# Will this change to a Trainium2 kernel pass its check?

The kernel runs 4 model parts in a row (deberta, vae, musicgen, opt350) on the 8 cores of one Trainium2 chip. It is written with Tile and Bass and kept as a source tree under src/, which a build step joins into one file. The check builds it, runs it in the instruction-level simulator with the race detector on, and compares the outputs with a reference. The source before the change passes.

## The change

~~~diff
--- a/src/deberta/attention.py
+++ b/src/deberta/attention.py
@@ -6,111 +6,143 @@
 LOWEST = -3.0e38
 UNITS = 5 * HEADS
 EARLY = 3
-V_AT = (0, 64, 192)
-def attend(k, d):
-    nc, arena = k.nc, k.arena
-    at = {name: {} for name in ("score", "top", "neg", "exp", "turn_a", "turn_b", "keep_a", "keep_b", "mix", "out")}
-    def score(u):
+STEPS = ("score", "top", "neg", "exp", "turn_a", "turn_b", "keep_a", "keep_b", "mix", "out", "turn_out", "send")
+class Attention:
+    def __init__(self, k, d, s):
+        self.k, self.d, self.nc, self.arena = k, d, k.nc, k.arena
+        self.pe, self.act, self.dve, self.pool = s.pe, s.act, s.dve, s.pool
+        self.window = s.dma["window"]
+        self.at = {name: {} for name in STEPS}
+    def scores(self, u):
+        return self.arena.bank(3 * (u % 2), 3)
+    def score(self, u):
         h, i = divmod(u, 5)
         p0 = 64 * (h % 2)
-        qT, kT = d.qT[h // 2][p0:p0 + 64, 128 * i:128 * i + 128], d.kT[h // 2][p0:p0 + 64, :]
+        qT, kT = self.d.qT[h // 2][p0:p0 + 64, 128 * i:128 * i + 128], self.d.kT[h // 2][p0:p0 + 64, :]
         if u > 1:
-            pe.after(dve, at["top"][u - 2])
+            self.pe.after(self.dve, self.at["top"][u - 2])
         if u > 5:
-            pe.after(dve, at["out"][u - 6])
-        ps = arena.bank(3 * (u % 2), 3)
+            self.pe.after(self.dve, self.at["out"][u - 6])
         for c0, c1 in ((0, 512), (512, 1024), (1024, 1280)):
-            mm = nc.tensor.matmul(ps[:, c0:c1], qT, kT[:, c0:c1], start=True, stop=True)
-        at["score"][u] = pe.up(mm)
-    def top(u):
+            mm = self.nc.tensor.matmul(self.scores(u)[:, c0:c1], qT, kT[:, c0:c1], start=True, stop=True)
+        self.at["score"][u] = self.pe.up(mm)
+    def top(self, u):
+        d, (h, i) = self.d, divmod(u, 5)
+        self.dve.after(self.pe, self.at["mix"][u - 4] if u > 3 else self.at["score"][u])
+        if u > 1:
+            self.dve.after(self.act, self.at["exp"][u - 2])
+        if u == 10:
+            self.dve.after(self.window)
+        win = d.win[h % 2][0][:] if i == 0 else d.win[h % 2][1][:, 1024 - 256 * i:1024 - 256 * i + TOKENS]
+        self.at["top"][u] = self.dve.up(self.nc.vector.tensor_tensor_reduce(
+            d.s[u % 2][:], self.scores(u)[:, 0:TOKENS], win, 1.0, LOWEST, ALU.add, ALU.max, d.small[:, u, 0:1]))
+    def negate(self, u):
+        small = self.d.small
+        self.pool.after(self.dve, self.at["top"][u])
+        self.at["neg"][u] = self.pool.up(self.nc.gpsimd.tensor_scalar(small[:, u, 1:2], small[:, u, 0:1], -1.0, None, ALU.mult))
+    def exp(self, u):
+        d = self.d
+        self.act.after(self.pool, self.at["neg"][u])
+        if u > 1:
+            self.act.after(self.pe, self.at["turn_b"][u - 2])
+        self.at["exp"][u] = self.act.up(self.nc.scalar.activation(
+            d.p[u % 2][:], d.s[u % 2][:], ACT.Exp, bias=d.small[:, u, 1:2], accum_out=d.small[:, u, 2:3]))
+    def turned(self, bank, n):
+        return self.arena.bank_bf(bank)[:, 0:128 * n].rearrange("p (a t) -> p a t", t=128)
+    def turn(self, u):
+        if u < UNITS:
+            self.pe.after(self.act, self.at["exp"][u])
+        if u > 0:
+            self.pe.after(self.dve, max(self.at["keep_a"].get(u - 1, 0), self.at["send"].get(u - 4, 0)))
+        if u < UNITS:
+            self.turn_blocks(u, "turn_a", self.turned(6, EARLY), 0)
+        if u >= 8:
+            self.turn_out(u - 3)
+        if u < UNITS:
+            if u > 0:
+                self.pe.after(self.act, self.at["keep_b"][u - 1])
+            self.turn_blocks(u, "turn_b", self.turned(7, 10 - EARLY), EARLY)
+    def turn_blocks(self, u, name, ps, first):
+        for r in range(ps.shape[1]):
+            block = self.d.p[u % 2][:, 128 * (first + r):128 * (first + r) + 128]
+            mm = self.nc.tensor.transpose(ps[:, r, :], block, self.k.consts.eye[:])
+        self.at[name][u] = self.pe.up(mm)
+    def turn_out(self, u):
         h, i = divmod(u, 5)
-        dve.after(pe, at["mix"][u - 4] if u > 3 else at["score"][u])
+        c0, p0 = (0, 0) if h == 1 else (128, 64)
+        self.pe.after(self.dve, self.at["out"][u])
+        ps = self.arena.bank_bf(6)[p0:128, 512:640]
+        self.at["turn_out"][u] = self.pe.up(self.nc.tensor.transpose(ps, self.d.mix[:, i, c0:c0 + 128 - p0], self.k.consts.eye[:]))
+    def keep_a(self, u):
+        self.dve.after(self.pe, self.at["turn_out"].get(u - 3, self.at["turn_a"][u]))
         if u > 1:
-            dve.after(act, at["exp"][u - 2])
-        if u == 10:
-            dve.after(window)
-        win = d.win[h % 2][0][:] if i == 0 else d.win[h % 2][1][:, 1024 - 256 * i:1024 - 256 * i + TOKENS]
-        at["top"][u] = dve.up(nc.vector.tensor_tensor_reduce(
-            d.s[u % 2][:], arena.bank(3 * (u % 2), 3)[:, 0:TOKENS], win, 1.0, LOWEST, ALU.add, ALU.max, d.small[:, u, 0:1]))
-    def negate(u):
-        pool.after(dve, at["top"][u])
-        at["neg"][u] = pool.up(nc.gpsimd.tensor_scalar(d.small[:, u, 1:2], d.small[:, u, 0:1], -1.0, None, ALU.mult))
-    def exp(u):
-        act.after(pool, at["neg"][u])
+            self.dve.after(self.pe, self.at["mix"][u - 2])
+        self.at["keep_a"][u] = self.dve.up(self.nc.vector.tensor_copy(self.d.pT[u % 2][:, 0:EARLY, :], self.turned(6, EARLY)))
+    def keep_b(self, u):
+        self.act.after(self.pe, self.at["turn_b"][u])
         if u > 1:
-            act.after(pe, at["turn_b"][u - 2])
-        at["exp"][u] = act.up(nc.scalar.activation(d.p[u % 2][:], d.s[u % 2][:], ACT.Exp, bias=d.small[:, u, 1:2]))
-    def turned(bank, n):
-        return arena.bank_bf(bank)[:, 0:128 * n].rearrange("p (a t) -> p a t", t=128)
-    def turn(u):
-        pe.after(act, at["exp"][u])
-        for name, bank, r0, r1 in (("a", 6, 0, EARLY), ("b", 7, EARLY, 10)):
-            if u > 0:
-                pe.after(dve if name == "a" else act, at["keep_" + name][u - 1])
-            ps = turned(bank, r1 - r0)
-            for r in range(r0, r1):
-                mm = nc.tensor.transpose(ps[:, r - r0, :], d.p[u % 2][:, 128 * r:128 * r + 128], k.consts.eye[:])
-            at["turn_" + name][u] = pe.up(mm)
-    def keep_a(u):
-        dve.after(pe, at["turn_a"][u])
-        if u > 1:
-            dve.after(pe, at["mix"][u - 2])
-        at["keep_a"][u] = dve.up(nc.vector.tensor_copy(d.pT[u % 2][:, 0:EARLY, :], turned(6, EARLY)))
-    def keep_b(u):
-        act.after(pe, at["turn_b"][u])
-        if u > 1:
-            act.after(pe, at["mix"][u - 2])
-        at["keep_b"][u] = act.up(nc.scalar.copy(d.pT[u % 2][:, EARLY:10, :], turned(7, 10 - EARLY)))
-    def mix(u):
-        h, c = u // 5, V_AT[u // 5]
-        pe.after(dve, at["keep_a"][u])
-        pe.after(act, at["keep_b"][u])
-        if u > 1:
-            pe.after(dve, at["out"][u - 2])
-        ps = arena.bank(3 * (u % 2) + 2)[:, 256:384]
+            self.act.after(self.pe, self.at["mix"][u - 2])
+        self.at["keep_b"][u] = self.act.up(self.nc.scalar.copy(self.d.pT[u % 2][:, EARLY:10, :], self.turned(7, 10 - EARLY)))
+    def mix(self, u):
+        d, h = self.d, u // 5
+        self.pe.after(self.dve, self.at["keep_a"][u])
+        self.pe.after(self.act, self.at["keep_b"][u])
+        if u > 3:
+            self.pe.after(self.dve, self.at["out"][u - 4])
         for r in range(10):
-            mm = nc.tensor.matmul(ps, d.v[:, r, c:c + 128], d.pT[u % 2][:, r, :], start=r == 0, stop=r == 9)
-        at["mix"][u] = pe.up(mm)
-    def out(u):
+            mm = self.nc.tensor.matmul(self.mixed(u), d.pT[u % 2][:, r, :], d.v[:, r, 64 * h:64 * h + 64], start=r == 0, stop=r == 9)
+        self.at["mix"][u] = self.pe.up(mm)
+    def mixed(self, u):
+        return self.scores(u)[:, TOKENS:TOKENS + 64]
+    def out(self, u):
+        d, (h, i) = self.d, divmod(u, 5)
+        inv = d.small[:, u, 3:4]
+        self.dve.after(self.act, self.at["exp"][u])
+        self.dve.up(self.nc.vector.reciprocal(inv, d.small[:, u, 2:3]))
+        self.dve.after(self.pe, self.at["mix"][u])
+        self.dve.after(self.dve)
+        self.at["out"][u] = self.dve.up(self.nc.vector.tensor_scalar(d.mix[:, i, 64 * h:64 * h + 64], self.mixed(u), inv, None, ALU.mult))
+    def send(self, u):
         h, i = divmod(u, 5)
-        rows, sums = (slice(0, 64), slice(64, 128)) if h == 0 else (slice(64, 128), slice(0, 64))
-        ps = backwards(arena.bank(3 * (u % 2) + 2)[:, 256:384])
-        to = (d.mixA if h < 2 else d.mixB)[rows]
+        rows = slice(0, 128) if h == 1 else slice(64, 128)
+        ps = backwards(self.arena.bank_bf(6)[rows, 512:640])
+        to = (self.d.mixA if h == 1 else self.d.mixB)[rows]
         to, q = (to[:, :, 0:16], 16) if i == 0 else (to[:, 2 * i - 2:2 * i, 16:80], 64)
-        dve.after(pe, at["mix"][u])
-        inv, view = d.inv[rows, u % 2, :], ps.rearrange("p (s q) -> p s q", q=q)
-        dve.up(nc.vector.reciprocal(inv, ps[sums]))
-        dve.after(dve)
-        at["out"][u] = dve.up(nc.vector.tensor_tensor(to, view[rows], inv.rearrange("p (s q) -> p s q", q=q), ALU.mult))
+        self.dve.after(self.pe, self.at["turn_out"][u])
+        self.at["send"][u] = self.dve.up(self.nc.vector.tensor_copy(to, ps.rearrange("p (s q) -> p s q", q=q)))
+def attend(k, d):
     with k.sections.open("d_attend", dma=("window",)) as s:
-        pe, act, dve, pool, window = s.pe, s.act, s.dve, s.pool, s.dma["window"]
-        score(0)
-        for tick in range(UNITS + 4):
-            if tick + 1 < UNITS:
-                score(tick + 1)
-            if tick < UNITS:
-                top(tick)
-                negate(tick)
-            if 1 <= tick < UNITS + 1:
-                exp(tick - 1)
+        a = Attention(k, d, s)
+        a.score(0)
+        for tick in range(UNITS + 5):
+            live = lambda back: 0 <= tick - back < UNITS
+            if live(-1):
+                a.score(tick + 1)
+            if live(0):
+                a.top(tick)
+                a.negate(tick)
+            if live(1):
+                a.exp(tick - 1)
             if tick == 5:
-                nc.sync.wait_ge(dve.sem, at["top"][4])
+                k.nc.sync.wait_ge(s.dve.sem, a.at["top"][4])
                 for dma in load_window(k, d, 2):
-                    window.up(dma, 16)
-            if 2 <= tick < UNITS + 2:
-                turn(tick - 2)
-            if 4 <= tick:
-                out(tick - 4)
-            if 2 <= tick < UNITS + 2:
-                keep_a(tick - 2)
-                keep_b(tick - 2)
-            if 3 <= tick < UNITS + 3:
-                mix(tick - 3)
-            if tick == 13:
-                dve.last(d.mixA)
-        dve.last(d.mixB, *d.s, *d.pT, d.small, d.inv, arena.psum, *d.win[0], *d.win[1])
-        act.last(*d.s, *d.p, *d.pT, d.small, arena.psum)
-        pool.last(d.small)
-        pe.last(*d.qT, *d.kT, *d.p, *d.pT, d.v, arena.psum, k.consts.eye)
-        window.last(*d.win[0])
+                    a.window.up(dma, 16)
+            if tick >= 2:
+                a.turn(tick - 2)
+            if live(4):
+                a.out(tick - 4)
+            if live(2):
+                a.keep_a(tick - 2)
+                a.keep_b(tick - 2)
+            if live(5) and tick - 5 >= 5:
+                a.send(tick - 5)
+            if live(3):
+                a.mix(tick - 3)
+            if tick == 14:
+                s.dve.last(d.mixA)
+        s.dve.last(d.mixB, d.mix, *d.s, *d.pT, d.small, k.arena.psum, *d.win[0], *d.win[1])
+        s.act.last(*d.s, *d.p, *d.pT, d.small, k.arena.psum)
+        s.pool.last(d.small)
+        s.pe.last(*d.qT, *d.kT, *d.p, *d.pT, d.v, d.mix, k.arena.psum, k.consts.eye)
+        a.window.last(*d.win[0])
 
--- a/src/deberta/plan.py
+++ b/src/deberta/plan.py
@@ -17,8 +17,9 @@
         self.kT = [at(f"d_kT{i}", [128, TOKENS], BF, o + 2_560 * i) for i in range(2)]
         o += 5_120
         self.qT = [at(f"d_qT{i}", [128, QUERIES], BF, o + 1_280 * i) for i in range(2)]
-        self.v = at("d_v", [128, TOKENS // 128, 320], BF, o + 2_560)
-        o += 8_960
+        self.v = at("d_v", [128, TOKENS // 128, 192], BF, o + 2_560)
+        self.mix = at("d_mix", [128, 5, 192], BF, o + 6_400)
+        o += 8_320
         self.win = [(at(f"d_winA{i}", [128, TOKENS], BF, o + 6_656 * i), at(f"d_winB{i}", [128, 2048], BF, o + 6_656 * i + 2_560)) for i in range(2)]
         o += 13_312
         self.pT = [at(f"d_pT{i}", [128, 10, 128], BF, o + 2_560 * i) for i in range(2)]
@@ -31,8 +32,7 @@
         o += 5_120
         self.small = at("d_small", [128, 15, 4], F32, o)
         self.b_v = at("d_bv", [128, 192], BF, o + 256)
-        self.inv = at("d_inv", [128, 2, 128], F32, o + 640)
-        o += 1_664
+        o += 640
         self.w_oA = at("d_w_oA", [128, 4, KB * 128], BF, o)
         self.w_oB = at("d_w_oB", [128, 2, KB * 128], BF, o + 6_144)
         o += 9_216
--- a/src/deberta/qkv.py
+++ b/src/deberta/qkv.py
@@ -6,8 +6,6 @@
     nc, bank = k.nc, k.arena.bank
     w_q, w_k, w_v = d.w_qkv
     n = 0
-    nc.gpsimd.memset(d.v[:, :, 64:128], 1.0)
-    nc.gpsimd.memset(d.v[:, :, 192:256], 1.0)
     for half, width in ((0, 128), (1, 64)):
         for c0, c1 in ((0, 512), (512, 1024), (1024, 1280)):
             ps = bank(n % 8)[0:width, 0:c1 - c0]
@@ -25,7 +23,5 @@
         ps = bank(n % 8)[:, 0:192]
         n += 1
         accumulate(nc, ps, [(d.xT[:, a, 128 * i:128 * i + 128], w_v[:, a, :]) for a in range(KB)])
-        heads = lambda t: t.rearrange("p (h e) -> p h e", e=64)
-        out = d.v[:, i, :].rearrange("p (h e) -> p h e", e=64)[:, 0:5:2, :]
-        nc.vector.tensor_tensor(out, heads(ps), heads(d.b_v[:]), ALU.add)
+        nc.vector.tensor_tensor(d.v[:, i, :], ps, d.b_v[:], ALU.add)
 
~~~

## Review

The diff places a new d_mix in the bytes behind a narrower d_v and lowers later offsets in src/deberta/plan.py by 640 bytes, and by 1,664 in all behind d_small and d_bv. Starting from that hunk: at which offsets do d_v, d_mix, d_small, d_bv, mixA, mixB and the tiles after them lie, and what follows each one?

~~~text
$ cat -n src/deberta/plan.py | sed -n '1,60p'
1	from src.common.arena import BF, F32
2	from src.common.map import DEBERTA_DOWN, DEBERTA_TOKENS, DEBERTA_UP
3	from src.deberta.config import HALF, HB, KB, MINE, QUERIES, TOKENS
4	class Plan:
5	    def __init__(self, arena):
6	        at = arena.place
7	        self.w_up = at("d_w_up", [128, KB, HB * 128], BF, DEBERTA_UP)
8	        self.w_down = at("d_w_down", [128, HB, KB * 128], BF, DEBERTA_DOWN)
9	        o = DEBERTA_TOKENS
10	        self.xT = at("d_xT", [128, KB, TOKENS], BF, o)
11	        self.x = at("d_x", [128, TOKENS // 128, KB * 128], BF, o + 15_360)
12	        self.s = [at(f"d_s{i}", [128, TOKENS], F32, o + 15_360 + 5_120 * i) for i in range(2)]
13	        self.p = [at(f"d_p{i}", [128, TOKENS], BF, o + 25_600 + 2_560 * i) for i in range(2)]
14	        o += 30_720
15	        self.w_qkv = [at(f"d_w_{n}", [128, KB, 192], BF, o + 2_304 * i) for i, n in enumerate("qkv")]
16	        o += 6_912
17	        self.kT = [at(f"d_kT{i}", [128, TOKENS], BF, o + 2_560 * i) for i in range(2)]
18	        o += 5_120
19	        self.qT = [at(f"d_qT{i}", [128, QUERIES], BF, o + 1_280 * i) for i in range(2)]
20	        self.v = at("d_v", [128, TOKENS // 128, 320], BF, o + 2_560)
21	        o += 8_960
22	        self.win = [(at(f"d_winA{i}", [128, TOKENS], BF, o + 6_656 * i), at(f"d_winB{i}", [128, 2048], BF, o + 6_656 * i + 2_560)) for i in range(2)]
23	        o += 13_312
24	        self.pT = [at(f"d_pT{i}", [128, 10, 128], BF, o + 2_560 * i) for i in range(2)]
25	        self.xqT = at("d_xqT", [128, KB, QUERIES], BF, o)
26	        o += 7_680
27	        self.mixA = at("d_mixA", [128, 8, HALF], BF, o)
28	        self.mixB = at("d_mixB", [128, 8, HALF], BF, o + 1_280)
29	        self.gotA = at("d_gotA", [128, 8, HALF], BF, o + 2_560)
30	        self.gotB = at("d_gotB", [128, 8, HALF], BF, o + 3_840)
31	        o += 5_120
32	        self.small = at("d_small", [128, 15, 4], F32, o)
33	        self.b_v = at("d_bv", [128, 192], BF, o + 256)
34	        self.inv = at("d_inv", [128, 2, 128], F32, o + 640)
35	        o += 1_664
36	        self.w_oA = at("d_w_oA", [128, 4, KB * 128], BF, o)
37	        self.w_oB = at("d_w_oB", [128, 2, KB * 128], BF, o + 6_144)
38	        o += 9_216
39	        self.xoT = at("d_xoT", [128, KB, MINE], BF, o)
40	        self.end = o + 1_920
41	        o = DEBERTA_TOKENS
42	        self.z = at("d_z", [128, KB, MINE], F32, o)
43	        self.work = at("d_work", [128, KB, MINE], F32, o + 3_840)
44	        self.x1 = at("d_x1", [128, KB, MINE], F32, o + 7_680)
45	        self.sq = at("d_sq", [128, KB, MINE], BF, o + 11_520)
46	        self.x1b = at("d_x1b", [128, KB, MINE], BF, o + 13_440)
47	        o += 15_360
48	        self.hid = at("d_hid", [128, HB, MINE], BF, o)
49	        self.stat = at("d_stat", [128, MINE], F32, o + 7_680)
50	        self.y0T = at("d_y0T", [128, KB, MINE], BF, o + 8_320)
51	        self.y0 = at("d_y0", [HALF, 2, KB * 128], BF, o + 10_240)
~~~

src/deberta/plan.py puts d_v at 2,560 and the patch puts d_mix at 6,400, just where ten rows of 192 two-byte values end; 1,920 more bytes reach the new 8,320. Line 1 imports BF and F32 from src/common/arena.py, and attention.py calls bank and bank_bf of the arena: what does place check, and how do bank and bank_bf map PSUM?

~~~text
$ cat -n src/common/arena.py | sed -n '1,50p'
1	from concourse import mybir
2	BF, F32 = mybir.dt.bfloat16, mybir.dt.float32
3	SIZE = 212_736
4	BANK = 512
5	class Arena:
6	    def __init__(self, tc, stack):
7	        self.nc = tc.nc
8	        self.base = -(-self.nc.sbuf_base // 64) * 64
9	        slack = self.base - self.nc.sbuf_base
10	        stack.enter_context(self.nc.sbuf_tensor("arena", [128, SIZE + slack], mybir.dt.uint8))
11	        self.psum = stack.enter_context(self.nc.psum_tensor("psum", [128, 8 * BANK], F32))
12	    def place(self, name, shape, dtype, offset):
13	        width = mybir.dt.size(dtype) if hasattr(mybir.dt, "size") else {BF: 2, F32: 4}[dtype]
14	        for n in shape[1:]:
15	            width *= n
16	        assert offset % 32 == 0 and 0 <= offset and offset + width <= SIZE, (name, offset, width)
17	        return self.nc.alloc_sbuf_tensor_at(name, shape, dtype, offset=self.base + offset)
18	    def bank(self, i, n=1):
19	        return self.psum[:, i * BANK:(i + n) * BANK]
20	    def bank_bf(self, i, n=1):
21	        return self.bank(i, n).bitcast(BF)
~~~

src/common/arena.py line 16 asserts 32-byte offsets and the SIZE limit, and lines 18-21 slice one PSUM tensor and cast it. No release logic stands there, so the order must come from the section, whose open, up, after and last attention.py uses. Which file defines these, and where do Plan fields such as d.v, d.small, d.inv, d.mix and end appear?

~~~text
$ grep -rnE 'def (open|up|after|last|wait|close|backwards|load_window)\b|\bd\.(v|inv|b_v|small|mix|win)\b|\.end\b|class (Section|Sections|Engine|Queue)|DEBERTA_TOKENS' src
src/deberta/plan.py:2:from src.common.map import DEBERTA_DOWN, DEBERTA_TOKENS, DEBERTA_UP
src/deberta/plan.py:9:        o = DEBERTA_TOKENS
src/deberta/plan.py:40:        self.end = o + 1_920
src/deberta/plan.py:41:        o = DEBERTA_TOKENS
src/deberta/attention.py:32:        win = d.win[h % 2][0][:] if i == 0 else d.win[h % 2][1][:, 1024 - 256 * i:1024 - 256 * i + TOKENS]
src/deberta/attention.py:34:            d.s[u % 2][:], arena.bank(3 * (u % 2), 3)[:, 0:TOKENS], win, 1.0, LOWEST, ALU.add, ALU.max, d.small[:, u, 0:1]))
src/deberta/attention.py:37:        at["neg"][u] = pool.up(nc.gpsimd.tensor_scalar(d.small[:, u, 1:2], d.small[:, u, 0:1], -1.0, None, ALU.mult))
src/deberta/attention.py:42:        at["exp"][u] = act.up(nc.scalar.activation(d.p[u % 2][:], d.s[u % 2][:], ACT.Exp, bias=d.small[:, u, 1:2]))
src/deberta/attention.py:72:            mm = nc.tensor.matmul(ps, d.v[:, r, c:c + 128], d.pT[u % 2][:, r, :], start=r == 0, stop=r == 9)
src/deberta/attention.py:81:        inv, view = d.inv[rows, u % 2, :], ps.rearrange("p (s q) -> p s q", q=q)
src/deberta/attention.py:111:        dve.last(d.mixB, *d.s, *d.pT, d.small, d.inv, arena.psum, *d.win[0], *d.win[1])
src/deberta/attention.py:112:        act.last(*d.s, *d.p, *d.pT, d.small, arena.psum)
src/deberta/attention.py:113:        pool.last(d.small)
src/deberta/attention.py:114:        pe.last(*d.qT, *d.kT, *d.p, *d.pT, d.v, arena.psum, k.consts.eye)
src/deberta/attention.py:115:        window.last(*d.win[0])
src/deberta/load.py:10:    k.nc.scalar.dma_start(out=d.b_v[:], in_=k.ins["deberta_b_v"][:].unsqueeze(0).to_broadcast([128, 192]))
src/deberta/load.py:11:def load_window(k, d, h):
src/deberta/load.py:13:    a, b = d.win[h % 2]
src/deberta/qkv.py:9:    nc.gpsimd.memset(d.v[:, :, 64:128], 1.0)
src/deberta/qkv.py:10:    nc.gpsimd.memset(d.v[:, :, 192:256], 1.0)
src/deberta/qkv.py:29:        out = d.v[:, i, :].rearrange("p (h e) -> p h e", e=64)[:, 0:5:2, :]
src/deberta/qkv.py:30:        nc.vector.tensor_tensor(out, heads(ps), heads(d.b_v[:]), ALU.add)
src/common/section.py:5:    def up(self, inst, by=1):
src/common/section.py:9:    def after(self, other, n=None):
src/common/section.py:11:    def last(self, *tensors):
src/common/section.py:14:class Sections:
src/common/section.py:19:    def open(self, name, dma=()):
src/common/section.py:26:class Section:
src/common/gemm.py:6:def backwards(ap, n=128):
src/common/map.py:10:DEBERTA_TOKENS = DEBERTA_DOWN + 36_864
src/common/map.py:11:DEBERTA_HEADS = DEBERTA_TOKENS + 30_720
src/common/map.py:13:MUSICGEN_DOWN = DEBERTA_TOKENS
src/common/map.py:14:OPT_TURNED = DEBERTA_TOKENS + 8_192
~~~

The grep places up, after, last and open in src/common/section.py, lines 5-26, and backwards in src/common/gemm.py line 6; Plan.end is read nowhere under that pattern outside plan.py. From after and last in the diff: does after(self) wait on the full own count, and how does last release a tile?

~~~text
$ cat -n src/common/section.py | sed -n '1,60p'
1	ENGINES = ("tensor", "scalar", "vector", "gpsimd", "sync")
2	class Steps:
3	    def __init__(self, engine, sem, done):
4	        self.engine, self.sem, self.done, self.n = engine, sem, done, 0
5	    def up(self, inst, by=1):
6	        inst.then_inc(self.sem, by)
7	        self.n += by
8	        return self.n
9	    def after(self, other, n=None):
10	        self.engine.wait_ge(other.sem, other.n if n is None else n)
11	    def last(self, *tensors):
12	        assert self.n, "nothing counted yet"
13	        self.done.setdefault((self.sem, self.n), []).extend(t if hasattr(t, "space") and hasattr(t, "ap") and not hasattr(t, "alloc_name") else t[:] for t in tensors)
14	class Sections:
15	    def __init__(self, tc, nc, sets=2):
16	        self.tc, self.nc, self.turn = tc, nc, 0
17	        self.sets = [{e: tc.alloc_semaphore(f"step_{e}_{i}") for e in ENGINES[:4]} for i in range(sets)]
18	        self.dma = {}
19	    def open(self, name, dma=()):
20	        sems = self.sets[self.turn % len(self.sets)]
21	        self.turn += 1
22	        for d in dma:
23	            if d not in self.dma:
24	                self.dma[d] = self.tc.alloc_semaphore(f"dma_{d}")
25	        return Section(self, name, sems, {d: self.dma[d] for d in dma})
26	class Section:
27	    def __init__(self, owner, name, sems, dma):
28	        self.done = {}
29	        self.guard = owner.tc.tile_critical(name=name, done=self.done)
30	        nc = owner.nc
31	        self.pe, self.act, self.dve, self.pool = (Steps(getattr(nc, e), sems[e], self.done) for e in ENGINES[:4])
32	        self.dma = {d: Steps(nc.sync, sem, self.done) for d, sem in dma.items()}
33	    def __enter__(self):
34	        self.guard.__enter__()
35	        return self
36	    def __exit__(self, *error):
37	        return self.guard.__exit__(*error)
~~~

src/common/section.py shows that after waits by default for the full count so far of the Steps it is given, that last files tensors in done under (semaphore, count), that Section passes done to tile_critical, and that open alternates between two semaphore sets. What remains undecided is how tile_critical uses done, which engine rules transpose imposes for an output at partition 64, and how accum_out starts: where are these defined in the library?

~~~text
$ grep -rnE 'def (tile_critical|transpose|activation|matmul|tensor_scalar)\b|accum_out|tile_position' lib/concourse
(library or docs, not printed)
~~~

The grep pointed to lib/concourse/tile_rust.pyi line 849 for tile_critical and to lib/concourse/bass_primitives_rust.pyi lines 615-737 for accum_out, matmul and transpose. The new d_mix and the DVE count are handed to tile_critical through done: what does it do with listed and unlisted tiles, and when does it clear the step semaphores?

~~~text
$ cat -n lib/concourse/tile_rust.pyi | sed -n '840,915p'
(library or docs, not printed)
~~~

The diff adds a transpose whose output begins at partition 64, a matmul with a 64-column moving operand, and an activation with accum_out. In lib/concourse/bass_primitives_rust.pyi, where the grep pointed to line 720 for matmul and to line 732 for a transpose, what does the stub say of placement on the PE array for transpose and matmul?

~~~text
$ cat -n lib/concourse/bass_primitives_rust.pyi | sed -n '685,760p'
(library or docs, not printed)
~~~

Lines 840-915 of tile_rust.pyi and 685-760 of bass_primitives_rust.pyi show nothing on clearing, release or a base partition of 64. Those three rules and the activation's sum still decide hazards. Which pages in docs/ describe done of tile_critical, accum_out of activation, output base partitions of transpose, and PSUM bank collisions?

~~~text
$ grep -rnE 'tile_critical|accum_out|done=|partition (0, 32|64|offset)|base partition|same (PSUM )?bank|PSUM bank|tile_position' docs
(library or docs, not printed)
~~~

The docs grep pointed to 02-tile.md lines 140-171 for done, to 303 for the PSUM collision of a PE write with a DVE read, and to 01-tensor-engine.md 431, where the tile position follows the start partitions. Open hazards: bank 6 now shared by keep_a and send, mix waiting for out[u-4], the sum's start, backwards on a bfloat16 slice, duplicate names. Where does src/ define or use these?

~~~text
$ grep -rnE 'class Attention|\bSTEPS\b|accum_out|backwards|\bAP\(|ap\.(ap|offset|tensor)|DEBERTA_HEADS|d\.(gotA|mixA|mixB)\b|\bTOKENS =|\bHALF =|QUERIES =|HEADS =' src
src/opt350/attention.py:26:    diagonal = bass.AP(flat.tensor, flat.offset, [flat.ap[0], [2 * B + 2, B], [1, 2]])
src/opt350/attention.py:36:    nc.scalar.activation(o.p[:], scores, ACT.Exp, bias=neg, scale=SCALE, accum_out=total)
src/deberta/config.py:6:HALF = 80
src/deberta/config.py:7:QUERIES = 640
src/deberta/layer.py:15:    scatter(k.tc, d.gotA[:], d.mixA[:], "R p S t -> S p R t")
src/deberta/layer.py:16:    scatter(k.tc, d.gotB[64:128], d.mixB[64:128], "R p S t -> S p R t")
src/deberta/attention.py:2:from src.common.gemm import backwards
src/deberta/attention.py:77:        ps = backwards(arena.bank(3 * (u % 2) + 2)[:, 256:384])
src/deberta/attention.py:78:        to = (d.mixA if h < 2 else d.mixB)[rows]
src/deberta/attention.py:110:                dve.last(d.mixA)
src/deberta/attention.py:111:        dve.last(d.mixB, *d.s, *d.pT, d.small, d.inv, arena.psum, *d.win[0], *d.win[1])
src/deberta/ffn.py:13:        pairs = [(d.w_oA[:, g, c], d.gotA[:, 2 * g:2 * g + 2, :]) for g in range(4)]
src/deberta/load.py:15:    yield k.nc.sync.dma_start(out=a[:], in_=bass.AP(bias, row + 1040 - k.parity * 16, [[32, 8], [1, 16], [1, TOKENS]]))
src/deberta/load.py:16:    yield k.nc.sync.dma_start(out=b[:], in_=bass.AP(bias, row + 64 - k.parity * 64, [[128, 2], [1, 64], [1, 2048]]))
src/deberta/load.py:45:    nc.vector.tensor_copy(d.xqT[:, :, 0:128].rearrange("p a (s q) -> p a s q", q=16), bass.AP(t, first.offset, [part, [TOKENS, KB], [32, 8], [1, 16]]))
src/deberta/load.py:47:    nc.vector.tensor_copy(d.xqT[:, :, 128:QUERIES].rearrange("p a (s q) -> p a s q", q=64), bass.AP(t, rest.offset, [part, [TOKENS, KB], [128, 8], [1, 64]]))
src/deberta/qkv.py:2:from src.common.gemm import accumulate, backwards
src/deberta/qkv.py:22:            out = backwards(d.qT[half][0:width, c0:c1])
src/musicgen/attention.py:31:        nc.scalar.activation(m.p[:, h, :], m.s[:, h, :], ACT.Exp, bias=neg, scale=SCALE, accum_out=total)
src/common/gemm.py:6:def backwards(ap, n=128):
src/common/gemm.py:7:    (part, p), (step, count) = ap.ap
src/common/gemm.py:9:    return bass.AP(ap.tensor, ap.offset + step * (n - 1), [[part, p], *runs, [-step, n]])
src/common/map.py:11:DEBERTA_HEADS = DEBERTA_TOKENS + 30_720
src/common/map.py:12:MUSICGEN_WEIGHTS = DEBERTA_HEADS
src/common/softmax.py:8:    nc.scalar.activation(p, scores, ACT.Exp, bias=neg, scale=scale, accum_out=total)
~~~

No second class Attention or STEPS exists in src/, and opt350, musicgen and softmax.py also pass accum_out. src/common/gemm.py line 9 rebuilds the view as bass.AP(ap.tensor, offset, pattern), and send gives it a bank_bf slice, cast by arena.py line 21. Does bitcast return an AP on a retyped tensor, or does the rebuilt AP fall back to the float32 of psum?

~~~text
$ grep -rnE 'def (bitcast|with_dtype|_bitcast)\b|\.bitcast\(|class AP\b|class (PSumTensorHandle|TensorHandle)|bass\.AP\(|bitcast' lib/concourse
(library or docs, not printed)
~~~

The grep did not settle it: lib/concourse/ap.pyi line 86 declares AP.bitcast, and the class stands at line 14; lib/concourse/tensor_handle.pyi line 47 declares a second bitcast that returns a handle. For the view that send reads, do the constructor and the attributes of AP carry a dtype of their own, or take it from the tensor?

~~~text
$ cat -n lib/concourse/ap.pyi | sed -n '10,89p'
(library or docs, not printed)
~~~

Lines 26-34 of lib/concourse/ap.pyi show a constructor without a dtype argument, so bitcast likely returns a retyped handle and backwards keeps bfloat16. Still open is the release of d_mix, of the shifted tiles and of mixA at tick 14. From 02-tile.md, where the earlier grep pointed to lines 140-171: what does done demand of placed tensors, counts and early release?

~~~text
$ cat -n docs/trainium-docs/programming-models/02-tile.md | sed -n '118,172p'
(library or docs, not printed)
~~~

Lines 147-171 of 02-tile.md showed that, with done=, Tile holds an instruction of the body back until what was issued ahead of the section on its tensors is done, that tensors which alloc_sbuf_tensor_at placed on shared bytes under different names count as aliases, and that the kernel orders the instructions within the body against each other. The diff lists d.mix under DVE and PE, and mixA after send(9) at tick 14. Does the check confirm that the in-body waits suffice?

## Verdict

1. The change puts queries on partitions, sums rows through accum_out, normalises into d_mix, and transposes through bank 6 into mixA and mixB.
2. Memory: in plan.py, d_v ends at 2,560 + 10*192*2 = 6,400, and d_mix at 6,400 + 5*192*2 = 8,320, the new step. arena.py line 16 accepts these offsets; done lists d.mix.
3. Mix bank: mix(u) formerly waited for out[u-2], now out[u-4]. At tick u+2 DVE issues out(u-2) before keep_a(u), and mix(u) waits for keep_a[u]; section.py lines 5-10 count both on one semaphore. Closed.
4. Bank 6 weighs most. PE issues turn_a(u), then turn_out(u-3). keep_a(u) waits for turn_out[u-3], send(u-3) follows on DVE, and turn(u+1) waits for the larger of keep_a[u] and send[u-3]. Closed.
5. Blocking: turn(t-2) needs counts of tick t-1; keep_a and send of tick t need that turn; mix(t-3) needs tick t-1. No cycle follows.
6. backwards (gemm.py line 9) rebuilds from ap.tensor; the AP constructor takes no dtype, so bfloat16 likely survives the cast. The bitcast code was not read: weighed as small.
7. The transpose at partition 64 fits the start-partition rule in 01-tensor-engine.md. How accum_out starts was not read; softmax.py line 8 uses it likewise. Open, weighed as small.

Forecast: passes.

## The check

~~~text
tile_stack_deberta_vae_musicgen_opt350.py: 36 modules, 1225 lines
Relative error of output 0 in the simulator: 2.747e-03
Relative error of output 1 in the simulator: 3.647e-03
Relative error of output 2 in the simulator: 4.579e-03
Relative error of output 3 in the simulator: 8.920e-03
1 passed
~~~

## What the pass rests on

The check passed, with relative errors from 2.747e-03 to 8.920e-03. Bank 6 was weighed most: the wait for the larger of keep_a and send at the head of turn seems to carry its reuse. Which after calls stand on PE and DVE in the changed attention.py, and is there another that orders send before the next turn_out?

~~~text
$ grep -rnE '\.after\(|def |bank_bf|a\.(score|top|out|keep_a|send|turn|mix)\(' src/deberta/attention.py
11:    def __init__(self, k, d, s):
16:    def scores(self, u):
18:    def score(self, u):
23:            self.pe.after(self.dve, self.at["top"][u - 2])
25:            self.pe.after(self.dve, self.at["out"][u - 6])
29:    def top(self, u):
31:        self.dve.after(self.pe, self.at["mix"][u - 4] if u > 3 else self.at["score"][u])
33:            self.dve.after(self.act, self.at["exp"][u - 2])
35:            self.dve.after(self.window)
39:    def negate(self, u):
41:        self.pool.after(self.dve, self.at["top"][u])
43:    def exp(self, u):
45:        self.act.after(self.pool, self.at["neg"][u])
47:            self.act.after(self.pe, self.at["turn_b"][u - 2])
50:    def turned(self, bank, n):
51:        return self.arena.bank_bf(bank)[:, 0:128 * n].rearrange("p (a t) -> p a t", t=128)
52:    def turn(self, u):
54:            self.pe.after(self.act, self.at["exp"][u])
56:            self.pe.after(self.dve, max(self.at["keep_a"].get(u - 1, 0), self.at["send"].get(u - 4, 0)))
63:                self.pe.after(self.act, self.at["keep_b"][u - 1])
65:    def turn_blocks(self, u, name, ps, first):
70:    def turn_out(self, u):
73:        self.pe.after(self.dve, self.at["out"][u])
74:        ps = self.arena.bank_bf(6)[p0:128, 512:640]
76:    def keep_a(self, u):
77:        self.dve.after(self.pe, self.at["turn_out"].get(u - 3, self.at["turn_a"][u]))
79:            self.dve.after(self.pe, self.at["mix"][u - 2])
81:    def keep_b(self, u):
82:        self.act.after(self.pe, self.at["turn_b"][u])
84:            self.act.after(self.pe, self.at["mix"][u - 2])
86:    def mix(self, u):
88:        self.pe.after(self.dve, self.at["keep_a"][u])
89:        self.pe.after(self.act, self.at["keep_b"][u])
91:            self.pe.after(self.dve, self.at["out"][u - 4])
95:    def mixed(self, u):
97:    def out(self, u):
100:        self.dve.after(self.act, self.at["exp"][u])
102:        self.dve.after(self.pe, self.at["mix"][u])
103:        self.dve.after(self.dve)
105:    def send(self, u):
(51 lines in all)
~~~

The lines show PE waiting at line 56 on the larger of keep_a and send; lines 23, 25, 54, 63, 73 and 88-91 wait on top, out, exp, keep_a and keep_b, none of them on send. Line 56 is thus the wait to remove for send. Does the race detector stop the kernel when turn waits for keep_a[u-1] but not for send[u-4]?

Line 56 guards bank 6, where keep_a reads columns 0-383 and send reads columns 512-639. On DVE, send(u-4) comes after keep_a(u-1) in the same tick. With the send term gone, PE may pass at keep_a[u-1] and write turn_a(u) and then turn_out(u-3) into bank 6 while send(u-4) still reads columns 512-639. The wait for out[u-3] at line 73 comes earlier in the order of DVE and does not cover send.

~~~diff
--- a/src/deberta/attention.py
+++ b/src/deberta/attention.py
@@ -53,7 +53,7 @@
         if u < UNITS:
             self.pe.after(self.act, self.at["exp"][u])
         if u > 0:
-            self.pe.after(self.dve, max(self.at["keep_a"].get(u - 1, 0), self.at["send"].get(u - 4, 0)))
+            self.pe.after(self.dve, self.at["keep_a"][min(u, UNITS) - 1])
         if u < UNITS:
             self.turn_blocks(u, "turn_a", self.turned(6, EARLY), 0)
         if u >= 8:
~~~

Data race: the run should stop with a RaceCondition on psum between the tensor_copy of send on DVE and a PE transpose into bank 6, most likely that of turn_out for the next unit.

~~~text
tile_stack_deberta_vae_musicgen_opt350.py: 36 modules, 1225 lines
E   concourse.bass_interp.WorkerRaceCondition: Worker process crashed during simulation: 1 (exit code 1), 2 (exit code 1), 3 (exit code 1), 4 (exit code 1), 5 (exit code 1), 6 (exit code 1), 7 (exit code 1), 8 (exit code 1)
E   Worker 1 raised bass_rust.PsumBankConflict: PSUM bank conflict (core 0): PE WRITE(psum) and the earlier DVE READ(psum) both use PSUM bank 6, partitions 0-31, and nothing orders them: the earlier instruction is DVE instruction #74 and engine PE is only synchronized with DVE instructions through #73. Two engines may not access one 2048-byte PSUM bank within the same 32-partition quadrant at the same time, reads included and whether or not their bytes overlap (here partitions 0-127 on DVE and 0-127 on PE): the bank is one single-ported RAM per partition and the hardware does not arbitrate. On trn2 the NEFF runs to completion and NRT reports TRAINIUM_NC_ERROR_TYPE_PSUM_COLLISION (NRT_EXEC_COMPLETED_WITH_ERR, code 1004), a colliding read can return corrupted data and a colliding Activation or DVE write is mostly dropped; measured for every pairing of a PE write, an Activation read or write and a DVE read or write in one block, clean across quadrants and across banks. Order the two with a semaphore wait, or put them on different banks. (neuron-cc's scheduler fences such pairs, in a pas
E   Prior Instruction I-983 : DVE TensorCopy wait:S[step_tensor_0]>=37 out=[dt.bfloat16@timed_kernel/d_mixA_129_set:[[640, 128], [80, 8], [1, 16]]] in=[dt.bfloat16@psum_set+6783:[[8192, 128], [-1, 128]]]  update:S[step_vector_0]++1 layer=timed_kernel
E   Current Instruction I-1012 :  PE Matmult wait:S[step_vector_0]>=34 out=[dt.bfloat16@psum_set+6144:[[8192, 128], [1, 128]]] in=[dt.bfloat16@timed_kernel/eye_95_set:[[128, 128], [1, 128]], dt.bfloat16@timed_kernel/d_p1_112_set:[[1280, 128], [1, 128]]] start_tensor_calc=True stop_tensor_calc=True is_transpose=True tile_size=(128, 128) tile_position=(0, 0)  layer=timed_kernel
E   Prior READ AP: PhysicalAccessPattern(ap=[[8192, 128], [-1, 128]], offset=6783, dtype=dt.bfloat16, dynamic_ap_info=None, memref='psum', memsetref='psum_set', shape_register=None, bass_ap=None)
E   Current WRITE AP: PhysicalAccessPattern(ap=[[8192, 128], [1, 128]], offset=6144, dtype=dt.bfloat16, dynamic_ap_info=None, memref='psum', memsetref='psum_set', shape_register=None, bass_ap=None)
E   Prior Instruction Traceback:
E     File "test_sim_stack_deberta_vae_musicgen_opt350.py", line 1161, in test_tile_stack_deberta_vae_musicgen_opt350
E       _rtest()
E     File "test_sim_stack_deberta_vae_musicgen_opt350.py", line 867, in test_tile_stack_deberta_vae_musicgen_opt350
E       _ret = tile_stack_deberta_vae_musicgen_opt350_kernel(tc, ins, outs)
E     File "src/main.py:8, in tile_stack_deberta_vae_musicgen_opt350_kernel
E       schedule__run(tc, ins, outs)
E     File "src/schedule.py:52, in schedule__run
E       deberta_layer__run(k, d)
E     File "src/deberta/layer.py:14, in deberta_layer__run
E       deberta_attention__attend(k, d)
E     File "src/deberta/attention.py:138, in deberta_attention__attend
E       a.send(tick - 5)
E     File "src/deberta/attention.py:112, in send
E       self.at["send"][u] = self.dve.up(self.nc.vector.tensor_copy(to, ps.rearrange("p (s q) -> p s q", q=q)))
E   Current Instruction Traceback:
E     File "test_sim_stack_deberta_vae_musicgen_opt350.py", line 1161, in test_tile_stack_deberta_vae_musicgen_opt350
E       _rtest()
E     File "test_sim_stack_deberta_vae_musicgen_opt350.py", line 867, in test_tile_stack_deberta_vae_musicgen_opt350
E       _ret = tile_stack_deberta_vae_musicgen_opt350_kernel(tc, ins, outs)
E     File "src/main.py:8, in tile_stack_deberta_vae_musicgen_opt350_kernel
E       schedule__run(tc, ins, outs)
E     File "src/schedule.py:52, in schedule__run
E       deberta_layer__run(k, d)
E     File "src/deberta/layer.py:14, in deberta_layer__run
E       deberta_attention__attend(k, d)
E     File "src/deberta/attention.py:131, in deberta_attention__attend
E       a.turn(tick - 2)
E     File "src/deberta/attention.py:58, in turn
E       self.turn_blocks(u, "turn_a", self.turned(6, deberta_attention__EARLY), 0)
E     File "src/deberta/attention.py:68, in turn_blocks
E       mm = self.nc.tensor.transpose(ps[:, r, :], block, self.k.consts.eye[:])
E   (The other workers' errors are in this exception's `raised`, and on stderr.)
1 failed
~~~

## Why

In src/deberta/attention.py, keep_a and send both read bank 6 of psum on DVE, and PE rewrites it. In the version that passed, turn makes PE wait for the larger of keep_a[u-1] and send[u-4]. With the send term removed, the run failed with PsumBankConflict on bank 6: PE was ordered behind DVE through #73, and send's copy was #74. The other waits were not isolated.

The try slipped in expecting turn_out as the most likely write: the reported write was turn_a's transpose at offset 6144, while send read from 6783 downwards, so the two shared the bank, not bytes.

In attend before the change and in the version that passed, PE's wait ahead of rewriting bank 6 reached the last DVE copy issued from it before; the run whose wait stopped one copy short, at keep_a, failed.

Read before the verdict: src/deberta/plan.py:1-60, src/common/arena.py:1-50, src/common/section.py:1-60, lib/concourse/tile_rust.pyi:840-915, lib/concourse/bass_primitives_rust.pyi:685-760, lib/concourse/ap.pyi:10-89, docs/trainium-docs/programming-models/02-tile.md:118-172.
